# Will this change to a Trainium2 kernel pass its check?

The kernel runs 4 model parts in a row (aimv2, gmlpb, mamba370, rnnt) on the 8 cores of one Trainium2 chip. It is written with Tile and Bass and kept as a source tree under src/, which a build step joins into one file. The check builds it, runs it in the instruction-level simulator with the race detector on, and compares the outputs with a reference. The source before the change passes.

## The change

~~~diff
--- a/src/aimv2/plan.py
+++ b/src/aimv2/plan.py
@@ -23,13 +23,13 @@
         "w_dn1": Buf([128, HT, 512], BF16, "m_out", "end"),
         "hid_ab": Buf([128, HT, 2, 96], BF16, "a_mlp", "end"),
         "act_ab": Buf([128, 2, 96], F32, "a_mlp", "a_mlp", 3),
-        "w_guC": Buf([128, 2, DK, 352], BF16, "g_out", "r_mlp"),
-        "w_dnC": Buf([128, 3, 1024], BF16, "g_out", "end"),
+        "w_guC": Buf([128, 2, DK, 352], BF16, "g_spat", "r_mlp"),
+        "w_dnC": Buf([128, 3, 1024], BF16, "g_spat", "end"),
         "h2_c_all": Buf([128, DK, 512], BF16, "m_in", "r_mlp"),
-        "act_c": Buf([128, 512], F32, "g_out", "end", 2),
-        "hid_c": Buf([128, 3, 512], BF16, "g_out", "end"),
-        "part_c": Buf([128, 8, DK, 64], BF16, "m_out", "end"),
-        "sums_c": Buf([128, 8, DK, 64], BF16, "r_rec", "end"),
+        "act_c": Buf([128, 512], F32, "m_mix", "end", 2),
+        "hid_c": Buf([128, 3, 512], BF16, "m_mix", "end"),
+        "part_c": Buf([128, 8, DK, 64], BF16, "m_mix", "end"),
+        "sums_c": Buf([128, 8, DK, 64], BF16, "m_out", "end"),
     }
     for i, (_, n) in enumerate(LOADS):
         b[f"w_gu{i}"] = Buf([128, 2, DK, 128 * n], BF16, "a_norm", "a_mlp")
@@ -45,7 +45,7 @@
             f"sq_{part}": Buf([128, DK, n], BF16, o, up),
             f"rs_{part}": Buf([128, n], F32, o, up),
             f"h2_{part}": Buf([128, 2, DK, n] if part == "ab" else [128, DK, n], BF16, "start" if part == "ab" else o, up),
-            f"y0T_{part}": Buf([128, DK, n], BF16, "a_mlp" if part == "ab" else "r_rec", end),
+            f"y0T_{part}": Buf([128, DK, n], BF16, "a_mlp" if part == "ab" else "m_out", end),
         }
         for half in range(2):
             if part == "ab":
--- a/src/mamba370/mix.py
+++ b/src/mamba370/mix.py
@@ -1,6 +1,6 @@
 from src.common.arena import BF16
 from src.common.env import ACT, ALU
-from src.common.tables import LOG_EXP, use
+from src.common.tables import EXP_TANH, use
 from src.common.tokens import by_owner, seq_views
 from src.mamba370.config import E, MYH, REST, T, TILES
 class Mix:
@@ -50,7 +50,7 @@
         env, nc = self.env, self.env.nc
         self.run, self.arg, self.link = {}, {}, {}
         accs = [env.bank(c, [128, T]) for c in range(2)]
-        use(env, LOG_EXP)
+        use(env, EXP_TANH)
         for h in range(2):
             self.masked(h, 2 + h % 2)
         self.fade(0)
@@ -61,6 +61,7 @@
                 self.fade(h + 1)
             if h + 2 < MYH:
                 self.masked(h + 2, 2 + h % 2)
+            env.background("c", 4)
             self.product(h, accs[h // 2][E * (h % 2) : E * (h % 2) + E])
             if h % 2:
                 c = h // 2
--- a/src/rnnt/recur.py
+++ b/src/rnnt/recur.py
@@ -29,7 +29,6 @@
         nc.vector.tensor_tensor(out=trail[:, :, i, :], in0=d[:], in1=n[:], op=ALU.add)
         nc.vector.tensor_tensor(out=state[:], in0=d[:], in1=n[:], op=ALU.add)
         old = state[:]
-        bg("y2", 1)
-        bg("c", 1)
+        bg("y2" if i < 5 else "rest" if i < 8 else "c", 1)
     return trail
 
--- a/src/schedule.py
+++ b/src/schedule.py
@@ -50,26 +50,24 @@
             bg.add("m", mamba.prm.prepare())
             bg("m", 5)
             gmlpb.spatial()
+            aimv2.tp.load()
             gmlpb.finish()
-            aimv2.tp.load()
-            mamba.prm.load_out(0, 4)
+            mamba.prm.load_out(0, 8)
             bg.finish("m")
             mamba.enter()
-            bg("c", 1)
-            warm(env, 6, 0)
+            bg("c", 2)
             mamba.scan()
-            bg("c", 1)
-            gmlpb.emit()
-            mamba.prm.load_out(4, 16)
+            mamba.prm.load_out(8, 16)
             rnnt.prm.load()
             for _ in mamba.prm.prepare_out(0, 16):
                 pass
-            bg("c", 4)
+            bg("c", 8)
             mamba.finish()
+            bg("c", 1)
+            gmlpb.emit()
             bg("rest", 1)
             rnnt.prm.fetch("w_o", "w_mup", "w_mdown")
             aimv2.mlp.load_down(1)
-            bg("c", 1)
             bg.add("y2", mamba.rest())
             rnnt.recur()
             store(env, "ab", 0)
~~~

## Review

The diff changes tile lifetimes in src/aimv2/plan.py, table use in src/mamba370/mix.py, background steps in src/rnnt/recur.py and the order in src/schedule.py. The first question is what the whole schedule is: which phase marks exist, in what order, and which background streams feed "c", "rest" and "y2".

~~~text
$ cat -n src/schedule.py | sed -n '1,80p'
1	from concourse import mybir
2	from src.aimv2 import mlp_tp
3	from src.aimv2 import plan as aimv2_plan
4	from src.aimv2.emit import store
5	from src.aimv2.stages import Aimv2
6	from src.common import consts, vectors
7	from src.common.background import Background
8	from src.common.env import Env
9	from src.common.exchange import Exchange
10	from src.common.sends import Outbox
11	from src.common.stream import Stream
12	from src.common.warm import warm
13	from src.gmlpb import plan as gmlpb_plan
14	from src.gmlpb.stages import Gmlpb
15	from src.mamba370 import plan as mamba_plan
16	from src.mamba370.stages import Mamba
17	from src.rnnt import plan as rnnt_plan
18	from src.rnnt.stages import Rnnt
19	E = mybir.EngineType
20	STAGES = "start a_norm a_qkv a_att a_oproj a_mlp g_in g_spat g_out m_in m_mix m_out r_in r_rec r_mlp end".split()
21	REMOTE = "got_ab got_c h2_ab part_got0 part_got1 g_side_all g_got m_h_all m_y1T_all m_got".split()
22	def run(tc, ins, outs):
23	    bufs = consts.BUFS | aimv2_plan.bufs() | gmlpb_plan.bufs() | mamba_plan.bufs() | rnnt_plan.bufs()
24	    with Env(tc, ins, outs, STAGES, bufs) as env:
25	        env.stream, env.background = Stream(env), Background()
26	        env.outbox = [Outbox(env, i) for i in range(4)]
27	        bg = env.background
28	        env.boxes = mlp_tp.boxes(env)
29	        env.exchange = Exchange(env, REMOTE, [o.box for o in env.outbox] + env.boxes, 20)
30	        with env.exchange.open(), tc.manual_schedule(engines={E.PE, E.Activation, E.DVE, E.SP}):
31	            vectors.clear_rows(env, ("aimv2", "gmlpb", "mamba", "rnnt", "long_row", "short_row", "tiny_row"))
32	            env.consts = consts.Consts(env)
33	            aimv2, gmlpb, mamba, rnnt = Aimv2(env), Gmlpb(env), Mamba(env), Rnnt(env)
34	            aimv2.attend(gmlpb.prm.load_pos)
35	            aimv2.cross()
36	            gmlpb.prm.load()
37	            stores = list(gmlpb.prm.turn_pos(range(4), (4, 5, 6, 7)))
38	            for keep in stores + list(gmlpb.prm.turn_pos((4, 5), (4, 5))):
39	                keep()
40	            gmlpb.prm.sort_pos()
41	            gmlpb.prm.vec.turn(6)
42	            warm(env, 12, 6)
43	            bg.add("g", gmlpb.prm.gains(3))
44	            aimv2.feed_forward(gmlpb.prm.load_in)
45	            env.stream.hold(aimv2.mlp.last)
46	            gmlpb.prm.load_out()
47	            mamba.prm.load()
48	            gmlpb.norm()
49	            gmlpb.project(aimv2.first_rows)
50	            bg.add("m", mamba.prm.prepare())
51	            bg("m", 5)
52	            gmlpb.spatial()
53	            gmlpb.finish()
54	            aimv2.tp.load()
55	            mamba.prm.load_out(0, 4)
56	            bg.finish("m")
57	            mamba.enter()
58	            bg("c", 1)
59	            warm(env, 6, 0)
60	            mamba.scan()
61	            bg("c", 1)
62	            gmlpb.emit()
63	            mamba.prm.load_out(4, 16)
64	            rnnt.prm.load()
65	            for _ in mamba.prm.prepare_out(0, 16):
66	                pass
67	            bg("c", 4)
68	            mamba.finish()
69	            bg("rest", 1)
70	            rnnt.prm.fetch("w_o", "w_mup", "w_mdown")
71	            aimv2.mlp.load_down(1)
72	            bg("c", 1)
73	            bg.add("y2", mamba.rest())
74	            rnnt.recur()
75	            store(env, "ab", 0)
76	            env.outbox[1].store([lambda t: t[:, :]])
77	            rnnt.finish()
78	            for name in ("c", "rest"):
79	                bg.finish(name)
80	            env.outbox[2].store([lambda t: t[:, :]])
~~~

Lines 20 and 50 to 80 answered the order: STAGES is fixed, before the change these lines give "c" one unit ahead of the scan and further ones after it, and gmlpb.emit moves behind mamba.finish. The hazards are arena overlap, unit counts in "c", table thrash and DMA queue order. Named in the diff, src/aimv2/plan.py comes next: which sizes and lifetimes do its tiles have, y0T_c among them?

~~~text
$ cat -n src/aimv2/plan.py | sed -n '1,75p'
1	from src.aimv2.config import DK, E, HEADS, HT, LOADS, PARTS, T, TILES
2	from src.common import vectors
3	from src.common.arena import BF16, F32, Buf
4	def bufs():
5	    b = {
6	        "x": Buf([128, 1024], BF16, "start", "a_norm", 10),
7	        "xn": Buf([128, 1024], BF16, "a_norm", "a_norm", 4),
8	        "x_sq": Buf([128, 1024], BF16, "a_norm", "a_norm", 2),
9	        "g_a16": Buf([128, DK], BF16, "start", "a_norm"),
10	        "g_a": Buf([128, DK], F32, "start", "a_norm"),
11	        "x_rs": Buf([128, 2], F32, "start", "a_norm", 4),
12	        "hT": Buf([128, DK, T], BF16, "a_norm", "a_att"),
13	        "w_qkv": Buf([128, 3, DK, E], BF16, "start", "a_att"),
14	        "qT": Buf([128, T], BF16, "a_qkv", "a_mlp"),
15	        "kT": Buf([128, T], BF16, "a_qkv", "a_mlp"),
16	        "v": Buf([128, TILES, E], BF16, "a_qkv", "a_mlp"),
17	        "att_p": Buf([128, T], BF16, "a_att", "a_mlp", 2),
18	        "att_pt": Buf([128, TILES, 128], BF16, "a_att", "a_mlp", 2),
19	        "att_s": Buf([128, 4], F32, "a_att", "a_mlp", 4),
20	        "att_o": Buf([128, E], BF16, "a_att", "a_mlp", 2),
21	        "w_o": Buf([128, HEADS, 1024], BF16, "a_norm", "m_in"),
22	        "w_dn0": Buf([128, HT, 512], BF16, "a_norm", "a_mlp"),
23	        "w_dn1": Buf([128, HT, 512], BF16, "m_out", "end"),
24	        "hid_ab": Buf([128, HT, 2, 96], BF16, "a_mlp", "end"),
25	        "act_ab": Buf([128, 2, 96], F32, "a_mlp", "a_mlp", 3),
26	        "w_guC": Buf([128, 2, DK, 352], BF16, "g_out", "r_mlp"),
27	        "w_dnC": Buf([128, 3, 1024], BF16, "g_out", "end"),
28	        "h2_c_all": Buf([128, DK, 512], BF16, "m_in", "r_mlp"),
29	        "act_c": Buf([128, 512], F32, "g_out", "end", 2),
30	        "hid_c": Buf([128, 3, 512], BF16, "g_out", "end"),
31	        "part_c": Buf([128, 8, DK, 64], BF16, "m_out", "end"),
32	        "sums_c": Buf([128, 8, DK, 64], BF16, "r_rec", "end"),
33	    }
34	    for i, (_, n) in enumerate(LOADS):
35	        b[f"w_gu{i}"] = Buf([128, 2, DK, 128 * n], BF16, "a_norm", "a_mlp")
36	    for part, att, o, up, end in (("ab", "a_att", "a_oproj", "a_mlp", "end"), ("c", "a_att", "a_mlp", "m_in", "end")):
37	        n = PARTS[part][0]
38	        b |= {
39	            f"x_own_{part}": Buf([n, 1024], BF16, "a_norm", "a_att"),
40	            f"xT_{part}": Buf([128, DK, n], BF16, "a_norm" if part == "ab" else "a_att", up),
41	            f"mix_{part}": Buf([128, HEADS, n], BF16, att, up),
42	            f"got_{part}": Buf([128, HEADS, n], BF16, "start", up),
43	            f"x2_{part}": Buf([128, DK, n], F32, o, end),
44	            f"xg_{part}": Buf([128, DK, n], BF16, o, up),
45	            f"sq_{part}": Buf([128, DK, n], BF16, o, up),
46	            f"rs_{part}": Buf([128, n], F32, o, up),
47	            f"h2_{part}": Buf([128, 2, DK, n] if part == "ab" else [128, DK, n], BF16, "start" if part == "ab" else o, up),
48	            f"y0T_{part}": Buf([128, DK, n], BF16, "a_mlp" if part == "ab" else "r_rec", end),
49	        }
50	        for half in range(2):
51	            if part == "ab":
52	                born, dies = ("a_mlp", "g_in") if half == 0 else ("m_out", "end")
53	                b |= {f"part_own{half}": Buf([128, 4, 96], F32, born, dies), f"part_peer{half}": Buf([128, 4, 96], F32, born, dies)}
54	                b[f"part_got{half}"] = Buf([128, 4, 96], F32, "start", dies)
55	            b[f"y0_{part}{half}"] = Buf([n, 512], BF16, "g_in" if part == "ab" else "r_in", "end")
56	    return b | vectors.bufs("aimv2", 8, "start", "a_att", "a_mlp")
~~~

The lines gave it: y0T_c was born in r_rec and now in m_out; w_guC and w_dnC move from g_out to g_spat, act_c, hid_c from g_out to m_mix, part_c from m_out to m_mix, sums_c from r_rec to m_out. The import of mlp_tp at src/schedule.py:2 leads on: which units does the "c" stream hold, in what order, and which tiles does each touch?

~~~text
$ cat -n src/aimv2/mlp_tp.py | sed -n '1,80p'
1	from concourse import bass
2	from src.aimv2.config import DK, TP, TP_TILES
3	from src.aimv2.mlp import silu_times
4	from src.common.arena import BF16
5	from src.common.env import ALU
6	from src.common.tokens import C, CORES
7	def boxes(env):
8	    return [env.nc.dram_tensor(n, [CORES, 128, DK, C], BF16) for n in ("h2_c_box", "part_c_box")]
9	class MlpTp:
10	    def __init__(self, env):
11	        self.env = env
12	    def load(self):
13	        env, ins = self.env, self.env.ins
14	        self.w, self.w_dn = env.tile("w_guC"), env.tile("w_dnC")
15	        cols = bass.ds(env.pid * TP, TP)
16	        env.stream.weights(self.w, *((self.w[:, j], ins[f"aimv2_w_{key}"][:, cols].rearrange("(k p) h -> p k h", p=128)) for j, key in enumerate(("gate", "up"))))
17	        for m, (h0, n) in enumerate(TP_TILES):
18	            env.stream.load(self.w_dn[:n, m, :], ins["aimv2_w_down"][bass.ds(env.pid * TP + h0, n), :])
19	    def run(self, x2, h2):
20	        env, nc = self.env, self.env.nc
21	        box, back = env.boxes
22	        flat = env.tile("h2_c_all")[:].rearrange("p a b -> p (a b)").rearrange("p (r k n) -> p r k n", r=CORES, k=DK)
23	        env.exchange.broadcast(box[:], h2[:], repeat="R p k n -> S R p k n")
24	        env.stream.load(flat.rearrange("p r k n -> p r (k n)"), box[:].rearrange("r p k n -> p r (k n)"))
25	        yield
26	        hid = env.tile("hid_c")
27	        for m, (h0, n) in enumerate(TP_TILES):
28	            ps = [env.bank(b, [128, CORES, C]) for b in (4, 5)]
29	            for j in range(2):
30	                for k in range(DK):
31	                    nc.tensor.matmul(ps[j][:n], self.w[:, j, k, h0 : h0 + n], flat[:, :, k, :], start=k == 0, stop=k == DK - 1)
32	                    if k % 4 == 3:
33	                        yield
34	            silu_times(env, hid[:n, m, :], env.tile("act_c")[:n], *(p[:n].rearrange("p r c -> p (r c)") for p in ps))
35	            yield
36	        banks, part = env.banks([4, 5]), env.tile("part_c")
37	        for d in range(DK):
38	            ps = banks.tile([128, CORES, C])
39	            for m, (_, n) in enumerate(TP_TILES):
40	                nc.tensor.matmul(ps[:], self.w_dn[:n, m, 128 * d : 128 * d + 128], hid[:n, m, :], start=m == 0, stop=m == 2)
41	            nc.scalar.copy(out=part[:, :, d, :], in_=ps[:])
42	            yield
43	        sums, self.y0T = env.tile("sums_c"), env.tile("y0T_c")
44	        env.exchange.broadcast(back[:], part[:], rearrange="R p S d n -> S R p d n")
45	        env.stream.load(sums[:].rearrange("p r d n -> p r (d n)"), back[:].rearrange("r p d n -> p r (d n)"))
46	        yield
47	        ps = env.bank(4, [128, DK, C])
48	        for r in range(CORES):
49	            nc.tensor.matmul(ps[:], env.consts.ident[:], sums[:, r], start=r == 0, stop=r == CORES - 1)
50	        nc.vector.tensor_tensor(out=self.y0T[:], in0=ps[:], in1=x2[:], op=ALU.add)
51	        yield
~~~

The allocation of tiles by stage is not yet seen; Env at src/schedule.py:24 takes STAGES and bufs, and the diff moves the first stage of several lifetimes. Where are the arena and the background steps implemented, and where is each of the streams "c", "rest" and "y2" called and fed?

~~~text
$ grep -rnE 'background|bg\(|bg\.|STAGES|stage\(|class Arena|\.enter\(|def (get|tile|alloc|place)' src
src/main.py:5:def tile_stack_aimv2_gmlpb_mamba370_rnnt_kernel(tc, ins: dict, outs: list) -> None:
src/aimv2/stages.py:1:from src.aimv2.attention import in_background, pipelined
src/aimv2/stages.py:44:        env.background.add("c", in_background(env, self.qkv, self.mix["c"], (8, 9)))
src/aimv2/stages.py:45:        env.background.add("c", self.rest_of_c())
src/aimv2/stages.py:50:        self.env.background.add("rest", self.rest())
src/aimv2/mlp.py:40:            env.background("c", 0 if m == 0 else 2 if m + 1 == HT else 1)
src/aimv2/mlp.py:41:            env.background("g", 1)
src/aimv2/mlp.py:44:        env.background.finish("g")
src/aimv2/attention.py:73:def in_background(env, qkv, mix, tiles):
src/schedule.py:7:from src.common.background import Background
src/schedule.py:20:STAGES = "start a_norm a_qkv a_att a_oproj a_mlp g_in g_spat g_out m_in m_mix m_out r_in r_rec r_mlp end".split()
src/schedule.py:24:    with Env(tc, ins, outs, STAGES, bufs) as env:
src/schedule.py:25:        env.stream, env.background = Stream(env), Background()
src/schedule.py:27:        bg = env.background
src/schedule.py:43:            bg.add("g", gmlpb.prm.gains(3))
src/schedule.py:50:            bg.add("m", mamba.prm.prepare())
src/schedule.py:51:            bg("m", 5)
src/schedule.py:56:            bg.finish("m")
src/schedule.py:57:            mamba.enter()
src/schedule.py:58:            bg("c", 1)
src/schedule.py:61:            bg("c", 1)
src/schedule.py:67:            bg("c", 4)
src/schedule.py:69:            bg("rest", 1)
src/schedule.py:72:            bg("c", 1)
src/schedule.py:73:            bg.add("y2", mamba.rest())
src/schedule.py:79:                bg.finish(name)
src/common/arena.py:29:def place(bufs, stages):
src/common/arena.py:36:class Arena:
src/common/arena.py:40:    def tile(self, name, shape=None):
src/common/arena.py:51:    def tile(self, shape, dtype=F32):
src/rnnt/recur.py:5:    nc, trail, bg = env.nc, env.tile("r_trail"), env.background
src/rnnt/recur.py:32:        bg("y2", 1)
src/rnnt/recur.py:33:        bg("c", 1)
src/rnnt/mlp.py:5:    nc, col, banks, bg = env.nc, prm.vec.col, env.banks([0, 1, 2, 3]), env.background
src/build.py:181:    def place(name):
~~~

In src/aimv2/mlp_tp.py, run() has one load unit, five units for each of three m, one for each d, one exchange and one final unit; it uses banks 4 and 5, act_c, hid_c, part_c. The grep located the arena and where the streams are called and fed. The diff puts units inside the scan of src/mamba370/mix.py, so the question is which banks the scan itself holds while they run.

~~~text
$ cat -n src/mamba370/mix.py | sed -n '1,80p'
1	from src.common.arena import BF16
2	from src.common.env import ACT, ALU
3	from src.common.tables import LOG_EXP, use
4	from src.common.tokens import by_owner, seq_views
5	from src.mamba370.config import E, MYH, REST, T, TILES
6	class Mix:
7	    def __init__(self, env, prm, proj, decay):
8	        self.env, self.prm, self.proj, self.decay = env, prm, proj, decay
9	        self.ut = proj.u[:, :, 3:]
10	        self.send, self.cb, self.vdt = (env.tile(f"m_{n}") for n in ("send", "cb", "vdt"))
11	    def pairs(self):
12	        nc, ut, cb = self.env.nc, self.ut, self.cb
13	        for b in range(TILES):
14	            ps, n = self.env.bank(6 + b % 2, [128, T]), T - 128 * b
15	            nc.tensor.matmul(ps[:, :n], ut[:, 2, 128 * b : 128 * b + 128], ut[:, 3, 128 * b :], start=True, stop=True)
16	            nc.vector.tensor_copy(out=cb[:, 128 * b : 128 * b + 128], in_=ps[:, :128])
17	            if b in REST:
18	                at, w = REST[b]
19	                nc.vector.tensor_copy(out=cb[:, at : at + w], in_=ps[:, 128:n])
20	    def values(self):
21	        nc = self.env.nc
22	        for b in range(TILES):
23	            ps = self.env.bank(6 + b % 2, [128, 2, 128], BF16)
24	            for c in range(2):
25	                nc.tensor.transpose(out=ps[:, c, :], in_=self.ut[:, c, 128 * b : 128 * b + 128], identity=self.env.consts.ident[:])
26	            dt = self.proj.dt[:, b, :].unsqueeze(2).to_broadcast([128, MYH, E])
27	            nc.vector.tensor_tensor(out=self.vdt[:, b].rearrange("p (h e) -> p h e", e=E), in0=ps[:].rearrange("p c (h e) -> p (c h) e", e=E), in1=dt, op=ALU.mult)
28	    def masked(self, h, bank):
29	        env, nc = self.env, self.env.nc
30	        self.run[h], self.arg[h] = self.decay.along(h, bank), env.tile("m_arg")
31	        for b in range(TILES):
32	            cut = slice(128 * b, 128 * b + 128)
33	            nc.vector.scalar_tensor_tensor(out=self.arg[h][:, cut], in0=self.run[h][:, cut], scalar=self.decay.minus_run[:, b, h : h + 1], in1=env.consts.causal[:], op0=ALU.add, op1=ALU.add)
34	    def fade(self, h):
35	        nc, fade = self.env.nc, self.env.tile("m_fade")
36	        nc.scalar.activation(out=fade[:, :T], in_=self.arg[h][:], func=ACT.Exp)
37	        for b, (at, n) in REST.items():
38	            nc.scalar.activation(out=fade[:, at : at + n], in_=self.run[h][:, T - n :], func=ACT.Exp, bias=self.decay.minus_run[:, b, h : h + 1])
39	        self.link[h] = fade
40	    def product(self, h, rows):
41	        nc, fade = self.env.nc, self.link[h]
42	        nc.vector.tensor_tensor(out=fade[:], in0=fade[:], in1=self.cb[:], op=ALU.mult)
43	        for b in range(TILES):
44	            val = self.vdt[:, b, E * h : E * h + E]
45	            nc.tensor.matmul(rows[:, 128 * b : 128 * b + 128], val, fade[:, 128 * b : 128 * b + 128], start=False, stop=b == TILES - 1)
46	            if b in REST:
47	                at, n = REST[b]
48	                nc.tensor.matmul(rows[:, T - n :], val, fade[:, at : at + n], start=False, stop=False)
49	    def heads(self):
50	        env, nc = self.env, self.env.nc
51	        self.run, self.arg, self.link = {}, {}, {}
52	        accs = [env.bank(c, [128, T]) for c in range(2)]
53	        use(env, LOG_EXP)
54	        for h in range(2):
55	            self.masked(h, 2 + h % 2)
56	        self.fade(0)
57	        for c in range(2):
58	            nc.tensor.matmul(accs[c][:], self.prm.skip[:, c, :], self.ut[:, c, :], start=True, stop=False)
59	        for h in range(MYH):
60	            if h + 1 < MYH:
61	                self.fade(h + 1)
62	            if h + 2 < MYH:
63	                self.masked(h + 2, 2 + h % 2)
64	            self.product(h, accs[h // 2][E * (h % 2) : E * (h % 2) + E])
65	            if h % 2:
66	                c = h // 2
67	                for out, view in zip(seq_views(self.send[:, c]), ("seq", "rest")):
68	                    nc.vector.tensor_tensor(out=out, in0=by_owner(accs[c][:], view), in1=by_owner(self.proj.gate[:, c, :], view), op=ALU.mult)
~~~

The grep lines src/aimv2/stages.py:44 and :45 and :50 show that "c" holds in_background and rest_of_c and that "rest" holds another generator. The question here is how many units come before run(), what "rest" reads (y0T from run() or not), and where the tiles of c become finished.

~~~text
$ cat -n src/aimv2/stages.py | sed -n '1,80p'
1	from src.aimv2.attention import in_background, pipelined
2	from src.aimv2.config import PARTS
3	from src.aimv2.emit import rows, send
4	from src.aimv2.mlp import Mlp
5	from src.aimv2.mlp_tp import MlpTp
6	from src.aimv2.norm_in import NormIn, own_x, own_xT
7	from src.aimv2.oproj import oproj
8	from src.aimv2.qkv import Qkv
9	from src.common.vectors import Vectors
10	class Aimv2:
11	    def __init__(self, env):
12	        self.env, ins = env, env.ins
13	        self.vec = Vectors(env, "aimv2", [("g_m", ins["aimv2_g_m"], 128)])
14	        self.qkv, self.mlp, self.tp = Qkv(env), Mlp(env), MlpTp(env)
15	    def attend(self, load_pos):
16	        env, qkv = self.env, self.qkv
17	        norm = NormIn(env, qkv)
18	        norm.load([0, 1])
19	        qkv.load_gain()
20	        for key, tiles in (("k", (2, 3)), ("q", (4, 5)), ("v", (6, 7, 8, 9))):
21	            qkv.load(key)
22	            norm.load(tiles)
23	        env.load_pid()
24	        own = {"ab": own_x(env, "ab")}
25	        self.vec.load()
26	        self.mlp.load_up(0, 2)
27	        self.w_o, self.got, self.mix = env.tile("w_o"), env.exchange.tiles["got_ab"], {p: env.tile(f"mix_{p}") for p in PARTS}
28	        env.stream.weights(self.w_o, (self.w_o[:], env.ins["aimv2_w_o"].rearrange("(k p) d -> p k d", p=128)))
29	        own["c"] = own_x(env, "c")
30	        load_pos()
31	        self.mlp.load_up(2, 3)
32	        self.mlp.load_down(0)
33	        self.xT = {}
34	        norm.run(lambda: self.xT.update(ab=own_xT(env, "ab", own["ab"], 0)))
35	        for n in pipelined(env, qkv, [(self.mix["ab"], i) for i in range(6)] + [(self.mix["c"], i) for i in (6, 7)]):
36	            if n == 6:
37	                env.exchange.broadcast(self.got[:], self.mix["ab"][:], rearrange="R p S k -> S p R k")
38	        self.xT["c"] = own_xT(env, "c", own["c"], 3)
39	        self.vec.turn(4)
40	    def cross(self):
41	        env = self.env
42	        self.x2, self.h2 = oproj(env, "ab", self.w_o, self.got, self.xT["ab"], self.vec, [0, 1], 2)
43	        env.exchange.swap(self.h2[:, 1], self.h2[:, 0])
44	        env.background.add("c", in_background(env, self.qkv, self.mix["c"], (8, 9)))
45	        env.background.add("c", self.rest_of_c())
46	    def feed_forward(self, then):
47	        self.env.y0T = self.mlp.run(self.h2, self.x2, then)
48	    def first_rows(self):
49	        self.env.y0_rows = rows(self.env, "ab", self.env.y0T, 0, 3)
50	        self.env.background.add("rest", self.rest())
51	    def rest(self):
52	        env = self.env
53	        send(env, "ab", env.y0_rows, 0)
54	        yield
55	        yield from self.mlp.project(1, (6, 7))
56	        send(env, "ab", rows(env, "ab", env.y0T, 1, 7), 1)
57	        yield
58	    def rest_of_c(self):
59	        env, got = self.env, self.env.exchange.tiles["got_c"]
60	        env.exchange.broadcast(got[:], self.mix["c"][:], rearrange="R p S k -> S p R k")
61	        yield
62	        x2, h2 = oproj(env, "c", self.w_o, got, self.xT["c"], self.vec, [4, 5], 6)
63	        yield
64	        yield from self.tp.run(x2, h2)
65	        for half in range(2):
66	            send(env, "c", rows(env, "c", self.tp.y0T, half, 5), half)
67	            yield
~~~

The grep showed Arena and place() at src/common/arena.py:29 to :51, which decide where tiles named in the diff lie. The question is how the first stage and last stage of a Buf turn into an address, and whether tile() enforces any stage.

~~~text
$ cat -n src/common/arena.py | sed -n '1,80p'
1	from dataclasses import dataclass
2	from math import prod
3	from concourse import mybir
4	BF16, F32 = mybir.dt.bfloat16, mybir.dt.float32
5	LIMIT, BANK = 207 * 1024, 2048
6	@dataclass
7	class Buf:
8	    shape: list
9	    dtype: object
10	    born: str
11	    dies: str
12	    slots: int = 1
13	    @property
14	    def bytes(self):
15	        size = prod(self.shape[1:]) * (2 if self.dtype == BF16 else 4)
16	        return (size + 31) // 32 * 32 * self.slots
17	def first_fit(bufs, stages, key):
18	    at, done = {}, []
19	    for name, b in sorted(bufs.items(), key=key):
20	        lo, hi = stages.index(b.born), stages.index(b.dies)
21	        assert lo <= hi, name
22	        off = 0
23	        for o, size, l, h in sorted(done):
24	            if l <= hi and lo <= h and o < off + b.bytes and off < o + size:
25	                off = o + size
26	        at[name] = off
27	        done.append((off, b.bytes, lo, hi))
28	    return max(o + s for o, s, _, _ in done), at
29	def place(bufs, stages):
30	    span = lambda b: stages.index(b.dies) - stages.index(b.born) + 1
31	    keys = [lambda kv: (-kv[1].bytes, kv[0]), lambda kv: (-kv[1].bytes * span(kv[1]), kv[0]), lambda kv: (-span(kv[1]), -kv[1].bytes, kv[0])]
32	    keys += [lambda kv: (kv[1].bytes < 4096, -span(kv[1]), -kv[1].bytes, kv[0]), lambda kv: (kv[1].bytes < 8192, stages.index(kv[1].born), -kv[1].bytes, kv[0])]
33	    top, at = min((first_fit(bufs, stages, k) for k in keys), key=lambda r: r[0])
34	    assert top <= LIMIT, f"SBUF plan needs {top} of {LIMIT} bytes"
35	    return at
36	class Arena:
37	    def __init__(self, env, stages, bufs):
38	        self.bufs, self.at, self.count = bufs, place(bufs, stages), {}
39	        self.sbuf, self.psum = env.pool("arena"), env.psum_pool("banks")
40	    def tile(self, name, shape=None):
41	        b, n = self.bufs[name], self.count.get(name, 0)
42	        self.count[name] = n + 1
43	        off = self.at[name] + b.bytes // b.slots * (n % b.slots)
44	        return self.sbuf.tile(list(shape or b.shape), b.dtype, offset=off, name=f"{name}_{n}")
45	    def bank(self, i, shape, dtype=F32):
46	        n = self.count[i] = self.count.get(i, 0) + 1
47	        return self.psum.tile(list(shape), dtype, offset=BANK * i, name=f"bank{i}_{n}")
48	class Banks:
49	    def __init__(self, arena, banks):
50	        self.arena, self.banks, self.n = arena, list(banks), 0
51	    def tile(self, shape, dtype=F32):
52	        self.n += 1
53	        return self.arena.bank(self.banks[(self.n - 1) % len(self.banks)], shape, dtype)
~~~

Mix uses banks 0, 1, 2, 3 in heads() and 6, 7 in pairs() and values(), so run()'s 4 and 5 are not named there. arena.py:17-27 places by sizes and stage labels, and keeps apart the tiles whose label ranges overlap; tile() checks no stage. Use outside the labels can therefore meet another tile's bytes. Which tiles of the other models are born or die in the labels m_mix, m_out, r_in or r_rec?

~~~text
$ grep -rnE 'Buf\(.*"(m_mix|m_out|r_in|r_rec)"' src
src/aimv2/plan.py:23:        "w_dn1": Buf([128, HT, 512], BF16, "m_out", "end"),
src/aimv2/plan.py:31:        "part_c": Buf([128, 8, DK, 64], BF16, "m_out", "end"),
src/aimv2/plan.py:32:        "sums_c": Buf([128, 8, DK, 64], BF16, "r_rec", "end"),
src/aimv2/plan.py:48:            f"y0T_{part}": Buf([128, DK, n], BF16, "a_mlp" if part == "ab" else "r_rec", end),
src/aimv2/plan.py:55:            b[f"y0_{part}{half}"] = Buf([n, 512], BF16, "g_in" if part == "ab" else "r_in", "end")
src/gmlpb/plan.py:7:        "long_row": Buf([128, HALF], BF16, "start", "r_in"),
src/mamba370/plan.py:15:        "m_heads": Buf([128, 3, MYH], F32, "g_in", "m_mix"),
src/mamba370/plan.py:17:        "m_skip": Buf([128, 2, 128], BF16, "g_in", "m_mix"),
src/mamba370/plan.py:18:        "m_w_o": Buf([128, INNER // 128, OUT], BF16, "g_out", "r_rec"),
src/mamba370/plan.py:25:        "m_y1T_all": Buf([128, 8, DK, 64], BF16, "start", "m_mix"),
src/mamba370/plan.py:26:        "m_y1T_nat": Buf([128, DK, T], BF16, "m_mix", "m_mix"),
src/mamba370/plan.py:27:        "m_u": Buf([128, 4, 3 + T], BF16, "m_in", "m_mix"),
src/mamba370/plan.py:28:        "m_gate": Buf([128, 2, T], BF16, "m_in", "m_mix"),
src/mamba370/plan.py:29:        "m_dt": Buf([128, TILES, MYH], F32, "m_in", "m_mix"),
src/mamba370/plan.py:30:        "m_da": Buf([128, TILES, MYH], BF16, "m_in", "m_mix"),
src/mamba370/plan.py:31:        "m_run_r": Buf([128, TILES, MYH], F32, "m_in", "m_mix"),
src/mamba370/plan.py:32:        "m_cb": Buf([128, PACK], BF16, "m_in", "m_mix"),
src/mamba370/plan.py:33:        "m_vdt": Buf([128, TILES, VAL], BF16, "m_in", "m_mix"),
src/mamba370/plan.py:34:        "m_arg": Buf([128, T], F32, "m_mix", "m_mix", 3),
src/mamba370/plan.py:35:        "m_fade": Buf([128, PACK], BF16, "m_mix", "m_mix", 3),
src/mamba370/plan.py:36:        "m_send": Buf([128, 2, 8, 64], BF16, "m_mix", "m_out"),
src/mamba370/plan.py:37:        "m_got": Buf([128, 8, 2, 64], BF16, "start", "r_rec"),
src/mamba370/plan.py:38:        "m_sq": Buf([128, 16, 64], BF16, "m_out", "m_out"),
src/mamba370/plan.py:39:        "m_rs_o": Buf([128, 64], F32, "m_out", "r_rec"),
src/mamba370/plan.py:40:        "m_x": Buf([128, DK, 64], BF16, "m_mix", "r_rec"),
src/mamba370/plan.py:41:        "m_y": Buf([128, 4, 64], F32, "m_out", "r_rec", 2),
src/mamba370/plan.py:42:        "y2T": Buf([128, OUT // 128, 64], BF16, "m_out", "end"),
src/mamba370/plan.py:43:        "y2": Buf([64, OUT], BF16, "r_rec", "end"),
src/rnnt/plan.py:9:        b[f"r_{key}"] = Buf([128, DK, SEQS], F32, "r_rec", "r_rec", 2)
src/rnnt/plan.py:11:        b[f"r_drive_{gate}"] = Buf([128, 2, STEPS, DK, SEQS], BF16, "r_in", "r_rec")
src/rnnt/plan.py:13:        "r_h0": Buf([SEQS, D], BF16, "g_out", "r_in"),
src/rnnt/plan.py:14:        "r_h0T": Buf([128, DK, SEQS], BF16, "r_in", "r_rec"),
src/rnnt/plan.py:15:        "r_trail": Buf([128, DK, STEPS, SEQS], BF16, "r_rec", "end"),
~~~

Those lines list the born and dying labels: many mamba work tiles die in m_mix, which matters if part_c, act_c, hid_c are claimed then, and of the mamba tiles listed y2T and y2 live past r_rec. The risk now is the count of "c" units at each call. Where do the generators yield, and what are HT, MYH and STEPS?

~~~text
$ grep -rnE '^ +(yield|def in_background|def rest|def project)|^[A-Z_, ]*\b(STEPS|HT|MYH|PARTS|LOADS|TP_TILES|C|DK)\b[A-Z_, ]*=|^ +bg(\(|\.finish\()"(y2|rest|c)|next\(|finish\("y2' src
src/aimv2/stages.py:51:    def rest(self):
src/aimv2/stages.py:54:        yield
src/aimv2/stages.py:55:        yield from self.mlp.project(1, (6, 7))
src/aimv2/stages.py:57:        yield
src/aimv2/stages.py:58:    def rest_of_c(self):
src/aimv2/stages.py:61:        yield
src/aimv2/stages.py:63:        yield
src/aimv2/stages.py:64:        yield from self.tp.run(x2, h2)
src/aimv2/stages.py:67:            yield
src/aimv2/config.py:2:T, D, DK = 1280, 1024, 8
src/aimv2/config.py:4:HID, HT, TP = 2816, 11, 352
src/aimv2/config.py:8:PARTS = {"ab": (A + B, range(0, 6)), "c": (C, range(6, 10))}
src/aimv2/config.py:9:TP_TILES = [(0, 128), (128, 128), (256, 96)]
src/aimv2/config.py:10:LOADS = [(0, 4), (4, 4), (8, 3)]
src/aimv2/mlp.py:48:    def project(self, half, banks):
src/aimv2/mlp.py:55:                yield
src/aimv2/mlp.py:64:        yield
src/aimv2/mlp.py:66:        yield
src/aimv2/mlp_tp.py:25:        yield
src/aimv2/mlp_tp.py:33:                        yield
src/aimv2/mlp_tp.py:35:            yield
src/aimv2/mlp_tp.py:42:            yield
src/aimv2/mlp_tp.py:46:        yield
src/aimv2/mlp_tp.py:51:        yield
src/aimv2/attention.py:69:        yield n
src/aimv2/attention.py:72:    yield n + 1
src/aimv2/attention.py:78:        yield
src/aimv2/attention.py:80:        yield
src/aimv2/attention.py:82:        yield
src/aimv2/attention.py:86:        yield
src/aimv2/attention.py:89:        yield
src/aimv2/qkv.py:19:    def project(self, j, t0, n):
src/schedule.py:58:            bg("c", 1)
src/schedule.py:61:            bg("c", 1)
src/schedule.py:67:            bg("c", 4)
src/schedule.py:69:            bg("rest", 1)
src/schedule.py:72:            bg("c", 1)
src/common/tokens.py:2:A, B, C = 64, 32, 64
src/common/exchange.py:16:            yield
src/common/background.py:10:                next(chain[0])
(62 lines in all)
~~~

HT is 11 and DK 8. The HT loop of src/aimv2/mlp.py:40 gives nine plus two units; attention.py has seven yields, five of them in in_background, whose loop was not shown; "y2" draining and STEPS were not shown. src/schedule.py:64 loads rnnt weights ahead of mamba.finish, and in the changed order bg("c", 8), which stands between the two, may claim sums_c and y0T_c. With which labels does src/rnnt/plan.py place those weights?

~~~text
$ cat -n src/rnnt/plan.py | sed -n '1,30p'
1	from src.common import vectors
2	from src.common.arena import BF16, F32, Buf
3	from src.rnnt.config import D, DK, HID, HT, SEQS, STEPS, T
4	def bufs():
5	    b = vectors.bufs("rnnt", 32, "g_in", "r_in", "end")
6	    for key, k, n, born, dies in (("w_in", DK, 1536, "g_out", "r_in"), ("w_back", DK, 1536, "g_out", "r_rec"), ("w_o", DK, D, "m_out", "end"), ("w_mup", DK, HID, "m_out", "end"), ("w_mdown", HT, D, "m_out", "end")):
7	        b[f"r_{key}"] = Buf([128, k, n], BF16, born, dies)
8	    for key in ("state", "r", "z", "n", "d"):
9	        b[f"r_{key}"] = Buf([128, DK, SEQS], F32, "r_rec", "r_rec", 2)
10	    for gate in "rz":
11	        b[f"r_drive_{gate}"] = Buf([128, 2, STEPS, DK, SEQS], BF16, "r_in", "r_rec")
12	    return b | {
13	        "r_h0": Buf([SEQS, D], BF16, "g_out", "r_in"),
14	        "r_h0T": Buf([128, DK, SEQS], BF16, "r_in", "r_rec"),
15	        "r_trail": Buf([128, DK, STEPS, SEQS], BF16, "r_rec", "end"),
16	        "r_x": Buf([128, DK, T], F32, "r_mlp", "end"),
17	        "r_xb": Buf([128, DK, T], BF16, "r_mlp", "r_mlp"),
18	        "r_h": Buf([128, DK, T], BF16, "r_mlp", "r_mlp"),
19	        "r_hid": Buf([128, HT, T], BF16, "r_mlp", "end"),
20	        "r_ln_c": Buf([128, DK, T], BF16, "r_mlp", "r_mlp"),
21	        "r_ln_sq": Buf([128, DK, T], BF16, "r_mlp", "r_mlp"),
22	        "r_ln_rs": Buf([128, T], F32, "r_mlp", "r_mlp"),
23	        "y3T": Buf([128, DK, T], BF16, "r_mlp", "end"),
24	        "y3": Buf([T, D], BF16, "r_mlp", "end"),
25	    }
~~~

Of the rnnt weights, r_w_in is labelled g_out to r_in, r_w_back g_out to r_rec, and w_o, w_mup, w_mdown from m_out, so placement keeps sums_c and y0T_c (m_out to end) off all five. recur.py, changed in the diff, now runs "rest" and "c" at chosen steps: which PSUM banks do the rnnt files hold, and what is STEPS?

~~~text
$ grep -rnE 'banks?\(|bg|background|STEPS\b.*=|start=|for i in|outbox|exchange|def ' src/rnnt
src/rnnt/drive.py:3:def drive(env, prm):
src/rnnt/drive.py:6:        ps = env.bank(bank, [128, DK, T])
src/rnnt/drive.py:10:                nc.tensor.matmul(ps[:, g, :], prm.w_in[:, k, cut], env.y2T[:, k, :T], start=k == 0, stop=False)
src/rnnt/drive.py:11:            nc.tensor.matmul(ps[:, g, :], prm.b_in[:, cut], env.consts.pick[:, 3, :T], start=False, stop=True)
src/rnnt/params.py:5:    def __init__(self, env):
src/rnnt/params.py:7:    def fetch(self, *keys):
src/rnnt/params.py:12:    def load(self):
src/rnnt/params.py:20:    def prepare(self):
src/rnnt/params.py:23:        self.h0T, ps = env.tile("r_h0T"), env.bank(2, [128, DK, SEQS], BF16)
src/rnnt/stages.py:7:    def __init__(self, env):
src/rnnt/stages.py:9:    def recur(self):
src/rnnt/stages.py:12:    def finish(self):
src/rnnt/recur.py:4:def recur(env, prm, drive):
src/rnnt/recur.py:5:    nc, trail, bg = env.nc, env.tile("r_trail"), env.background
src/rnnt/recur.py:8:    for i in range(STEPS):
src/rnnt/recur.py:13:            ps = env.bank(bank, [128, DK, SEQS])
src/rnnt/recur.py:17:                    nc.tensor.matmul(ps[:], env.consts.ident[:], drive[gate][:, j, i], start=j == 0, stop=False)
src/rnnt/recur.py:20:                    nc.tensor.matmul(ps[:, g, :], prm.w_back[:, k, 128 * (g0 + g) : 128 * (g0 + g) + 128], prev[:, k, :], start=gate == "n" and g == k == 0, stop=g == k == DK - 1)
src/rnnt/recur.py:32:        bg("y2", 1)
src/rnnt/recur.py:33:        bg("c", 1)
src/rnnt/config.py:1:STEPS, SEQS = 10, 6
src/rnnt/mlp.py:4:def mlp(env, prm, trail):
src/rnnt/mlp.py:5:    nc, col, banks, bg = env.nc, prm.vec.col, env.banks([0, 1, 2, 3]), env.background
src/rnnt/mlp.py:11:            nc.tensor.matmul(ps[:, d, :], prm.w_o[:, k, 128 * d : 128 * d + 128], flat[:, k, :], start=k == 0, stop=k == DK - 1)
src/rnnt/mlp.py:23:                nc.tensor.matmul(ps[:, m, :], prm.w_mup[:, k, 128 * (m0 + m) : 128 * (m0 + m) + 128], h[:, k, :], start=k == 0, stop=k == DK - 1)
src/rnnt/mlp.py:32:            nc.tensor.matmul(ps[:], prm.w_mdown[:, k, 128 * d : 128 * d + 128], hid[:, k, :], start=k == 0, stop=k == HT - 1)
src/rnnt/plan.py:4:def bufs():
src/rnnt/emit.py:4:def emit(env, y3T):
src/rnnt/emit.py:5:    nc, ps, y = env.nc, env.bank(0, [T, DK, 128], BF16), env.tile("y3")
src/rnnt/emit.py:9:    env.outbox[3].send(seq_parts(y))
~~~

STEPS is 10, so recur gives five "y2", three "rest" and two "c" units; the mlp uses banks 0 to 3, and drive.py:10 reads r_w_in and y2T. The bank variable of drive.py:6 and recur.py:13 was not shown. What do the y2 and outbox lines show?

~~~text
$ grep -rnE '\bbank\b.* in |in .*\bbank|y2T|"y2"|outbox\[|return drive|gate == "n"|bg\.finish|background\.finish|for tile|def (rest|emit|finish)|banks\(|\bg_.*: Buf.*"g_out"' src
src/aimv2/stages.py:51:    def rest(self):
src/aimv2/stages.py:58:    def rest_of_c(self):
src/aimv2/norm_in.py:12:        self.env, self.qkv, self.banks = env, qkv, env.banks([0, 1])
src/aimv2/mlp.py:29:        env, nc, banks = self.env, self.env.nc, self.env.banks([0, 1])
src/aimv2/mlp.py:44:        env.background.finish("g")
src/aimv2/mlp.py:50:        accs = [env.bank(b, [128, 2, 2, N]) for b in banks]
src/aimv2/mlp_tp.py:28:            ps = [env.bank(b, [128, CORES, C]) for b in (4, 5)]
src/aimv2/mlp_tp.py:36:        banks, part = env.banks([4, 5]), env.tile("part_c")
src/aimv2/attention.py:26:        nc, self.ps = self.env.nc, [self.env.bank(b, [128, 8, 128], BF16) for b in self.t_banks]
src/aimv2/attention.py:44:    def emit(self):
src/aimv2/qkv.py:8:        self.banks = env.banks([2, 3, 4, 5])
src/aimv2/qkv.py:48:        self.banks = self.env.banks([7, 6])
src/aimv2/emit.py:14:    env.outbox[0].send(parts)
src/aimv2/emit.py:17:    env.outbox[0].store([lambda t: t[lo:hi, 512 * half : 512 * half + 512]])
src/schedule.py:56:            bg.finish("m")
src/schedule.py:73:            bg.add("y2", mamba.rest())
src/schedule.py:76:            env.outbox[1].store([lambda t: t[:, :]])
src/schedule.py:79:                bg.finish(name)
src/schedule.py:80:            env.outbox[2].store([lambda t: t[:, :]])
src/schedule.py:84:            env.outbox[3].store([lambda t: t[:, :]])
src/common/env.py:21:    def banks(self, banks):
src/common/background.py:14:    def finish(self, name):
src/gmlpb/params.py:31:        for t, bank in zip(tiles, banks):
src/gmlpb/stages.py:17:        for _ in layer_norm(env, env.banks([0, 1]), h[:], env.y0T[:, :DK, :], tmp, DK, D):
src/gmlpb/stages.py:41:    def finish(self):
src/gmlpb/stages.py:43:    def emit(self):
src/gmlpb/stages.py:45:        env.outbox[1].send([(env.y1[at : at + n, :], lambda out, r, n=n, base=base: out[base + n * r : base + n * r + n, :]) for at, n, base in ((0, A, 0), (A, B, B0))])
src/gmlpb/project.py:23:    for c0, bank in zip(range(first, last, 4), banks):
src/gmlpb/plan.py:13:        "g_w_out": Buf([P, CT, D], BF16, "g_in", "g_out"),
src/gmlpb/plan.py:24:        "g_u": Buf([P, CT, N], BF16, "g_in", "g_out"),
src/gmlpb/plan.py:25:        "g_mixed": Buf([P, 2, 8, N], BF16, "g_spat", "g_out"),
src/gmlpb/plan.py:26:        "g_got": Buf([P, CT, N], BF16, "start", "g_out"),
src/gmlpb/plan.py:27:        "g_prod": Buf([P, CT, N], BF16, "g_out", "g_out"),
src/gmlpb/spatial.py:6:    accs = [(h, s0, n, at, env.bank(2 * h + j, [P, CORES, n])) for h in range(2) for j, (s0, n, at) in enumerate(((0, A, 0), (B0, B, A)))]
src/mamba370/stages.py:39:    def finish(self):
src/mamba370/stages.py:43:        self.env.y2T = self.out.y2T
src/mamba370/stages.py:44:    def rest(self):
src/mamba370/stages.py:46:        emit(self.env, self.env.y2T)
src/mamba370/mix.py:52:        accs = [env.bank(c, [128, T]) for c in range(2)]
src/mamba370/norm_in.py:13:    for bank, name, src in ((1, "m_h", h[:]), (2, "m_y1T", y1)):
(61 lines in all)
~~~

The last lines show gmlpb.emit at src/gmlpb/stages.py:45 sending env.y1 through outbox 1, still ahead of src/schedule.py:76; the number of units in mamba rest() was not shown. The banks of drive.py:6 and recur.py:13 were not shown, so that hazard stays open, as do memory total, exchange order and table contents. Does the kernel pass the check?

## Verdict

1. The change runs "c" earlier, inside the scan, claims its tiles earlier, gives recur "y2", "rest" and "c" units, moves gmlpb.emit and changes the table.
2. Units: mlp.py:40 gives 9 + 2 = 11. If in_background gives ten (five yields, two tiles; the loop was not read) and the got_c unit one, the 2 before the scan are oproj and the h2_c_all load, within m_in.
3. With MYH likely 4, the scan gives 16 units: 3 x 5 plus one d. They claim act_c, hid_c and part_c, now labelled m_mix. The next 8 are seven d units and the exchange, which claims sums_c and y0T_c, now m_out. The next is the sum in bank 4; two sends remain for steps 8 and 9 (STEPS 10).
4. The heaviest risk: sums_c or y0T_c on r_w_in (g_out to r_in), which drive.py:10 reads later. The labels now overlap, so arena.py:17-27 separates them.
5. Banks: heads() uses 0 to 3, run() 4 and 5. "rest" uses 6 and 7 in recur; the banks of drive and recur were not read. Those banks stay open and are likely free.
6. gmlpb.emit sends env.y1 before the store at schedule.py:76. The units of mamba rest() were not counted, so whether five "y2" units suffice is open.
7. Open: the SBUF total, exchange order, and the functions in EXP_TANH, which likely holds Exp. None shows a fault; passing is likely.

Forecast: passes.

## The check

~~~text
tile_stack_aimv2_gmlpb_mamba370_rnnt.py: 52 modules, 1670 lines
Relative error of output 0 in the simulator: 3.546e-03
Relative error of output 1 in the simulator: 5.654e-03
Relative error of output 2 in the simulator: 7.380e-03
Relative error of output 3 in the simulator: 8.677e-03
1 passed
~~~

## What the pass rests on

The check answered that the kernel passes. src/aimv2/mlp_tp.py:28 claims its pair of banks and keeps it over four yields, and the changed heads() now runs those units while accs, claimed from banks 0 and 1 at src/mamba370/mix.py:52, are still open. Does the change rest on these banks being disjoint, and does the build refuse the kernel once they are shared?

The bank pair 4 and 5 in MlpTp.run keeps the "c" matmuls off the accumulators that heads() claims in banks 0 and 1. The change puts four "c" units before product(0). With banks 0 and 1, the gate matmuls of m = 0 must wait until accs[0] is released. That release needs product(0), product(1) and the gating multiply, and the products stand behind those matmuls in the fixed order of PE. Each waits on the other, so the build should report a deadlock on a tile slot of bank 0.

~~~diff
--- a/src/aimv2/mlp_tp.py
+++ b/src/aimv2/mlp_tp.py
@@ -25,7 +25,7 @@
         yield
         hid = env.tile("hid_c")
         for m, (h0, n) in enumerate(TP_TILES):
-            ps = [env.bank(b, [128, CORES, C]) for b in (4, 5)]
+            ps = [env.bank(b, [128, CORES, C]) for b in (0, 1)]
             for j in range(2):
                 for k in range(DK):
                     nc.tensor.matmul(ps[j][:n], self.w[:, j, k, h0 : h0 + n], flat[:, :, k, :], start=k == 0, stop=k == DK - 1)
~~~

Likely a deadlock at the build: Tile's scheduler should find the matmul at src/aimv2/mlp_tp.py:31 or its tile in bank 0 waiting for the release of the accumulator from src/mamba370/mix.py:52, and the 8 cores should never run.

~~~text
tile_stack_aimv2_gmlpb_mamba370_rnnt.py: 52 modules, 1670 lines
E   concourse.bass_interp.DeadlockException: Deadlock detected!
E   Tile bank0_26_2546 (needed by I-2548, InstMatmult from src/aimv2/mlp_tp.py:31) is waiting for a slot of tag 'offset=0 bytes=2048 bufs=1 align_bytes=32' of pool 'banks' (bufs=1); all of that tag's slots are held by bank0_25_2500.
E   If the tiles on a line above must be live at the same time, raise bufs= for their tag or give some of them another tag.
E   If tiles on the same bytes must be live at the same time, give one of them other bytes, for example with offset= or a larger ring window.
Core 0 deadlocked waiting for tile slot bank0_26_2546 (space=PSUM, bytes=262144, tag=Some("offset=0 bytes=2048 bufs=1 align_bytes=32_banks_98")) in I-2548
(cores stuck: [0]; every core's waits and its program are in check.log)
1 failed
~~~

## Why

The change runs four "c" units before product(0) in heads() of src/mamba370/mix.py, where accs holds banks 0 and 1. MlpTp.run claims banks 4 and 5 at src/aimv2/mlp_tp.py:28, and this kernel passed. With that pair set to 0 and 1, the build stopped in a deadlock: bank0_26_2546, needed by the matmul at mlp_tp.py:31, waited for the slot held by bank0_25_2500, likely accs[0], whose products are written behind that matmul, while src/schedule.py:30 lists PE in manual_schedule. The message does not name the holder's line. The runs do not isolate the new labels, the unit counts, the table or the later gmlpb.emit. In these runs the changed order held with the "c" gate and up matmuls in banks 4 and 5, and failed with them in banks 0 and 1.

Read before the verdict: src/schedule.py:1-80, src/aimv2/plan.py:1-75, src/aimv2/mlp_tp.py:1-80, src/mamba370/mix.py:1-80, src/aimv2/stages.py:1-80, src/common/arena.py:1-80, src/rnnt/plan.py:1-30.
